# Will this change to a Trainium2 kernel pass its check?

The kernel runs 3 model parts in a row (stable3, qwenmoe, mobilellm) on the 8 cores of one Trainium2 chip. It is written with Tile and Bass and kept as a source tree under src/, which a build step joins into one file. The check builds it, runs it in the instruction-level simulator with the race detector on, and compares the outputs with a reference. The source before the change passes.

## The change

~~~diff
--- a/src/mobilellm/config.py
+++ b/src/mobilellm/config.py
@@ -36,5 +36,5 @@
         main, rest = w[:, 0:128].rearrange("r p n -> p r n"), w[:, 128:MINE]
         out.append(Load(f"mo_{name}", [128, TILES, 384], lambda t, main=main, rest=rest: [(t[:, 0:8, :], main), (t[:, 8, :], rest)]))
     wd = ins["mobilellm_w_down"].rearrange("(k p) n -> p k n", p=128)
-    return out + [Load("mo_down", [128, HID, D], lambda t: [(t[..., a:a + 384], wd[..., a:a + 384]) for a in (0, 384, 768)])]
+    return out + [Load("mo_down", [128, HID, D], lambda t: [(t[:], wd)])]
 
--- a/src/mobilellm/out.py
+++ b/src/mobilellm/out.py
@@ -2,7 +2,7 @@
 from src.common.lines import section
 from src.mobilellm.config import ROWS_MINE, SEQ, TILES
 OUT, SUM = 3, 4
-def run(kit, upto):
+def run(kit):
     nc, mem, stream = kit.nc, kit.mem, kit.stream
     pe, dve, freed = (kit.lines[n] for n in ("pe", "dve", "freed"))
     x2, pay, sq = mem["x2"], mem["pay"], mem["sq4"]
@@ -13,8 +13,6 @@
             for k in range(TILES):
                 mm = nc.tensor.matmul(mem.bank[OUT][:rows, 64 * i:64 * i + 48], lhsT=w[:, k, first:first + rows], rhs=mix[:, k],
                                       start=k == 0, stop=k == TILES - 1)
-                if i == k == 0:
-                    stream.issue(upto, hold=(pe, pe.inc(mm)))
         stream.free(mm, "mo_o")
         freed.wait(nc.vector, stream.count_of("mo_o"))
         for i, (first, rows) in enumerate(ROWS_MINE):
--- a/src/mobilellm/queries.py
+++ b/src/mobilellm/queries.py
@@ -3,7 +3,8 @@
 from src.common.kit import ACT, ALU, F32
 from src.common.products import fold
 from src.common.rms import inv_root
-from src.mobilellm.config import FLIP, NEW, QK, ROT, SEQ, SS, V
+from src.common.warm import warm
+from src.mobilellm.config import FLIP, NEW, QK, ROT, SCORES, SEQ, SS, V
 def add(kit):
     nc, mem, pe = kit.nc, kit.mem, kit.lines["pe"]
     gq, qk, sel = mem["gq"], mem["qk"], kit.c16["fold6"][:48, 0:32]
@@ -27,10 +28,13 @@
     for line, count in halves:
         line.wait(nc.tensor, count)
     op, ps = flip(kit, FLIP, [qk[:, 128 * j:128 * j + 128] for j in range(3)], 128)
-    [(_, flipped)] = deal(kit, [(pe, pe.inc(op), mem["qt"][:], ps[:, 0:384].rearrange("p (j c b) -> p j c b", j=3, c=4)[:, :, :, 0:SEQ])])
+    flips = pe.inc(op)
+    warm(kit, ROT, 1)
+    [(_, flipped)] = deal(kit, [(pe, flips, mem["qt"][:], ps[:, 0:384].rearrange("p (j c b) -> p j c b", j=3, c=4)[:, :, :, 0:SEQ])])
     dve.wait(nc.tensor, flipped)
     turned = pe.inc(nc.tensor.matmul(mem.bank[ROT][:, 0:72], lhsT=mem["turn"][:], rhs=mem["qt"][:].rearrange("p j c b -> p (j c b)"),
                                      start=True, stop=True))
+    warm(kit, SCORES, 2)
     rot = mem.bank[ROT][:, 0:72].rearrange("p (j c b) -> p j c b", j=3, c=4)
     shown = []
     for g, name in enumerate(("dve", "act")):
--- a/src/schedule.py
+++ b/src/schedule.py
@@ -42,7 +42,7 @@
     x.at("row parts").rows_to_owners((mem["got2"], mem["part2"], 0, 1152), (mem["got_o"], mem["part_o"], 0, 512))
 def third_layer(kit, mem, x):
     nc, outs = kit.nc, kit.outs
-    project.run(kit, "mo_up")
+    project.run(kit, "mo_down")
     x.at("qkv parts").sequences_to_owners(mem["gq"], mem["pq"])
     keys.run(kit)
     qwenmoe.rest(kit, (0,))
@@ -51,7 +51,7 @@
     qwenmoe.rest(kit, (1, 2))
     outputs.rows(kit, "y1a", "got2", 0, 3, 384, 1)
     outputs.rows(kit, "y0r", "got_o", 0, 1, 512, 7)
-    out.run(kit, "mo_down")
+    out.run(kit)
     x.at("h4").mine_to_all(mem["h4a"], mem["h4b"], mem["pay"], mem["ss_row"], mem["ss_all"])
     qwenmoe.rest(kit, (3,))
     mlp.run(kit)
~~~

## Review

The diff moves the issue point of mo_down from out.py to project.py through stream.issue, and adds warm calls in queries.py. This look asks where stream.issue, hold and warm are defined and called across src, starting from those names in the diff.

~~~text
$ grep -rnE 'stream\.(issue|free|need|take|count_of|wait|use)|def issue|def warm|warm\(|hold=|mo_down|mo_up' src
src/qwenmoe/down.py:23:        w = stream.wait(nc.tensor, load)
src/qwenmoe/down.py:35:                done += [(pe, pe.inc(mm))] if i < len(cols) - 1 else [(kit.lines["freed"], stream.count_of(load))]
src/qwenmoe/down.py:36:        stream.free(mm, load)
src/qwenmoe/experts.py:14:            w = stream.wait(nc.tensor, load)
src/qwenmoe/experts.py:19:            stream.free(mm, load)
src/qwenmoe/experts.py:33:    scaled_g = times_rows(gs, g, 3, [(dve, scaled), (dve, tmp_read), (freed, stream.count_of(f"qw_gate{e}1"))])
src/qwenmoe/experts.py:37:    waits = [(act, silued), (freed, stream.count_of(f"qw_up{e}1"))]
src/qwenmoe/layer.py:11:        kit.stream.issue(upto)
src/qwenmoe/layer.py:24:        warm(kit, 7, 2)
src/stable3/down.py:11:        w = stream.wait(nc.tensor, f"st_down{d}")
src/stable3/down.py:16:        stream.free(mms[-1], f"st_down{d}")
src/stable3/down.py:17:    return [(pe, pe.inc(mm)) for mm in mms[:3]] + [(kit.lines["freed"], stream.count_of("st_down4"))]
src/stable3/layer.py:15:        kit.stream.issue("st_down4")
src/stable3/layer.py:28:        kit.stream.issue(upto)
src/stable3/rest.py:15:        w = stream.wait(nc.tensor, "st_rest")
src/stable3/rest.py:20:        stream.free(mms[-1], "st_rest")
src/stable3/rest.py:21:        shown = deal(kit, [(freed, stream.count_of("st_rest"), mem["part_o"][:], ps)])
src/stable3/rest.py:22:        warm(kit, 0, 7)
src/stable3/gate_up.py:12:            w = stream.wait(nc.tensor, load)
src/stable3/gate_up.py:29:            stream.free(mm, load)
src/stable3/gate_up.py:37:        ready = silu(kit, part, mem.bank[GATE[bank]][:rows, cols], freed, stream.count_of("st_gate4"))
src/stable3/gate_up.py:38:        up = (kit.lines["pe"], up_done) if bank == 0 else (freed, stream.count_of("st_up4"))
src/mobilellm/config.py:39:    return out + [Load("mo_down", [128, HID, D], lambda t: [(t[..., a:a + 384], wd[..., a:a + 384]) for a in (0, 384, 768)])]
src/mobilellm/mlp.py:21:        w = stream.wait(nc.tensor, f"mo_{name}")
src/mobilellm/mlp.py:26:        stream.free(mm, f"mo_{name}")
src/mobilellm/mlp.py:37:                    (dve, at), (freed, stream.count_of(f"mo_{name}"))) for name, b in (("gate", GATE), ("up", UP))]
src/mobilellm/mlp.py:42:    w = stream.wait(nc.tensor, "mo_down")
src/mobilellm/mlp.py:48:        done.append((pe, pe.inc(mms[-1])) if c < 2 else (kit.lines["freed"], stream.count_of("mo_down")))
src/mobilellm/mlp.py:49:    stream.free(mms[-1], "mo_down")
src/mobilellm/mlp.py:54:        warm(kit, SPARE, 8)
src/mobilellm/mlp.py:57:        warm(kit, SPARE, 1)
src/mobilellm/project.py:27:    w = stream.wait(nc.tensor, "mo_qkv")
src/mobilellm/project.py:41:        done.append((pe, pe.inc(mms[-1])) if c < 4 else (kit.lines["freed"], stream.count_of("mo_qkv")))
src/mobilellm/project.py:42:    stream.free(mms[-1], "mo_qkv")
src/mobilellm/project.py:49:        stream.issue(upto, hold=(kit.lines["pe"], folded))
src/mobilellm/project.py:50:        warm(kit, SPARE, 3)
src/mobilellm/attend.py:7:    v = stream.wait(nc.tensor, "mo_v")
src/mobilellm/attend.py:23:    stream.free(mm, "mo_v")
src/mobilellm/attend.py:26:    done, out = (kit.lines["freed"], stream.count_of("mo_v")), []
src/mobilellm/softmax.py:14:    warm(kit, ROT, 5)
(54 lines in all)
~~~

The result places the stream calls: issue with hold at src/mobilellm/project.py:49, free and wait across the layers, but no definition of stream.issue or warm. This look asks which files define the stream class, the warm helper and the bank constants ROT, SCORES, FLIP and SPARE.

~~~text
$ grep -rnE 'def (issue|warm|wait|free|count_of|deal|flip)\(|Stream|^[A-Z0-9, _]*(ROT|SCORES|FLIP|SPARE|SS|NEW)\b[A-Z0-9, _]* = |class |import .*(ROT|SCORES|FLIP|SPARE|NEW)|\[(ROT|SCORES|FLIP|SPARE|NEW|SS)\]|(flip|warm)\(kit, ' src
src/qwenmoe/config.py:8:FOLD, SUM, FLIP = (0, 1), 2, (3, 4)
src/qwenmoe/layer.py:24:        warm(kit, 7, 2)
src/qwenmoe/head.py:6:from src.qwenmoe.config import FLIP, FOLD, SUM
src/qwenmoe/head.py:26:            op, ps = flip(kit, b, [h[:, 256 * c + j:256 * c + 256:2] for j in range(2)], 128)
src/stable3/norm.py:5:from src.stable3.config import CHUNKS, FLIP, J, VEC
src/stable3/norm.py:14:    op, ps = flip(kit, VEC, [mem["vec_in"][:, j:512:J] for j in range(J)], 10)
src/stable3/norm.py:47:        op, ps = flip(kit, FLIP[c % 4], [z[:, 512 * c + j:512 * c + 512:J] for j in range(J)], 96)
src/stable3/config.py:7:FLIP = (4, 5, 6, 7)
src/stable3/rest.py:22:        warm(kit, 0, 7)
src/mobilellm/queries.py:6:from src.mobilellm.config import FLIP, NEW, QK, ROT, SEQ, SS, V
src/mobilellm/queries.py:15:    nc.tensor.matmul(mem.bank[SS][:32, 0:1], lhsT=kit.c32["fold6"][:48, 0:32], rhs=squares, start=True, stop=True)
src/mobilellm/queries.py:16:    summed = pe.inc(nc.tensor.matmul(mem.bank[SS][:108, 1:2], lhsT=kit.c32["rows18"][:48, :], rhs=squares, start=True, stop=True))
src/mobilellm/queries.py:22:    inv_root(kit, st[:108, 47:48], mem.bank[SS][:108, 1:2], st[:108, 45:46], 1152)
src/mobilellm/queries.py:23:    return inv_root(kit, st[:32, 46:47], mem.bank[SS][:32, 0:1], st[:32, 44:45], 1152)
src/mobilellm/queries.py:29:    op, ps = flip(kit, FLIP, [qk[:, 128 * j:128 * j + 128] for j in range(3)], 128)
src/mobilellm/queries.py:32:    turned = pe.inc(nc.tensor.matmul(mem.bank[ROT][:, 0:72], lhsT=mem["turn"][:], rhs=mem["qt"][:].rearrange("p j c b -> p (j c b)"),
src/mobilellm/queries.py:34:    rot = mem.bank[ROT][:, 0:72].rearrange("p (j c b) -> p j c b", j=3, c=4)
src/mobilellm/config.py:7:NEW = 96
src/mobilellm/config.py:13:SPARE = 4
src/mobilellm/config.py:14:KEY_FLIP = (0, 1)
src/mobilellm/config.py:15:QK, V, SS, FLIP, ROT, SCORES, MIX, PN = (0, 3), 1, 2, 4, 7, 0, 2, 1
src/mobilellm/mlp.py:8:from src.mobilellm.config import D, HID, SPARE, TILES
src/mobilellm/mlp.py:54:        warm(kit, SPARE, 8)
src/mobilellm/mlp.py:57:        warm(kit, SPARE, 1)
src/mobilellm/project.py:6:from src.mobilellm.config import PROJECT, ROWS_MINE, SPARE, SQ, XT
src/mobilellm/project.py:50:        warm(kit, SPARE, 3)
src/mobilellm/attend.py:4:from src.mobilellm.config import E, FLIP, MIX, PAIRS, PN, QK, ROT, SCORES, SEQ, SS, V
src/mobilellm/softmax.py:5:from src.mobilellm.config import FLIP, KEYS, NEW, PAIRS, PN, ROT, SCORES, SEQ
src/mobilellm/softmax.py:11:        mm = nc.tensor.matmul(mem.bank[SCORES][:, 0:KEYS], lhsT=mem["sparse"][:, 128 * i:128 * i + 128], rhs=mem["kt"][:, i, 0:KEYS],
src/mobilellm/softmax.py:14:    warm(kit, ROT, 5)
src/mobilellm/softmax.py:18:    st, p, sc = mem["stat"], mem["p"], mem.bank[SCORES]
src/mobilellm/softmax.py:37:    op, ps = flip(kit, FLIP, [mem["pb"][:, (NEW + 1) * s:(NEW + 1) * s + 96] for s in range(2)], 108, 128)
src/mobilellm/keys.py:4:from src.mobilellm.config import E, KEY_FLIP, NEW, PAIRS
src/schedule.py:7:from src.common.stream import Stream
src/schedule.py:27:        kit.stream = Stream(kit, loads(ins))
src/common/flip.py:2:def flip(kit, bank, views, width, pitch=None):
src/common/evacuate.py:1:def deal(kit, jobs, order="dve act"):
src/common/products.py:6:class Spot:
src/common/warm.py:1:def warm(kit, bank, count):
src/common/kit.py:10:class Kit:
(53 lines in all)
~~~

The result places Stream in src/common/stream.py (imported at src/schedule.py:7), warm in src/common/warm.py:1, and gives QK = (0, 3), FLIP = 4, ROT = 7 and SCORES = 0 at src/mobilellm/config.py:15. This look asks how Stream issues loads, places them, waits on reuse and counts their arrival.

~~~text
$ cat -n src/common/stream.py | sed -n '1,70p'
1	from dataclasses import dataclass, field
2	from src.common.arena import RING, size_of
3	from src.common.kit import BF16
4	from src.common.lines import Line
5	SEMS = 16
6	@dataclass
7	class Load:
8	    name: str
9	    shape: list
10	    pieces: object
11	    tensor: object = None
12	    ready: int = 0
13	    line: object = None
14	    after: int = -1
15	    dmas: list = field(default_factory=list)
16	class Stream:
17	    def __init__(self, kit, loads):
18	        self.kit, self.loads, self.issued, self.released = kit, loads, 0, 0
19	        self.by_name = {ld.name: ld for ld in loads}
20	        self.lines = [Line(kit.tc, f"load{i}") for i in range(SEMS)]
21	        for line in self.lines:
22	            kit.lines[line.name] = line
23	        self.freed = kit.lines["freed"] = Line(kit.tc, "freed")
24	        self.plan()
25	    def plan(self):
26	        at, spans, counts = 0, [], [0] * SEMS
27	        for i, ld in enumerate(self.loads):
28	            n = size_of(ld.shape, BF16)
29	            if at + n > RING:
30	                at = 0
31	            ld.tensor = self.kit.mem.put(f"w{i}", ld.shape, BF16, self.kit.mem.ring_at + at)
32	            ld.after = max([i - SEMS] + [k for k, (a, b) in enumerate(spans) if a < at + n and at < b])
33	            spans.append((at, at + n))
34	            at += n
35	            ld.line, ld.dmas = self.lines[i % SEMS], ld.pieces(ld.tensor)
36	            counts[i % SEMS] += 16 * len(ld.dmas)
37	            ld.ready = counts[i % SEMS]
38	        for i in range(1, len(self.loads)):
39	            self.loads[i].after = max(self.loads[i].after, self.loads[i - 1].after)
40	    def issue(self, upto, hold=None):
41	        sync = self.kit.nc.sync
42	        if hold:
43	            hold[0].wait(sync, hold[1])
44	        last = self.loads.index(self.by_name[upto])
45	        while self.issued <= last:
46	            ld = self.loads[self.issued]
47	            if ld.after >= 0:
48	                self.freed.wait(sync, ld.after + 1)
49	            for dst, src in ld.dmas:
50	                count = ld.line.inc(sync.dma_start(out=dst, in_=src), 16)
51	            assert count == ld.ready
52	            self.issued += 1
53	    def wait(self, engine, name):
54	        ld = self.by_name[name]
55	        ld.line.wait(engine, ld.ready)
56	        return ld.tensor
57	    def free(self, inst, name):
58	        assert self.loads[self.released].name == name, (name, self.loads[self.released].name)
59	        self.released += 1
60	        self.freed.inc(inst)
61	    def count_of(self, name):
62	        return self.loads.index(self.by_name[name]) + 1
63	    def begin(self):
64	        self.first = self.released, self.issued
65	    def ends(self, sec):
66	        for i in range(self.first[0], self.released):
67	            sec.ends(self.freed, i + 1, self.loads[i].tensor)
68	        for ld in self.loads[max(self.released, self.first[1]):self.issued]:
69	            sec.ends(ld.line, ld.ready, ld.tensor)
~~~

Stream.issue puts each load on nc.sync, behind a freed wait of ld.after + 1 where ld.after is not negative (lines 47-50), with placement in a ring of RING bytes (lines 25-39), and ready counts 16 per piece. This look asks for the sizes and order of the mo_ loads, since config.py is changed by the diff.

~~~text
$ cat -n src/mobilellm/config.py | sed -n '1,40p'
1	from src.common.stream import Load
2	D, MINE = 1152, 144
3	SEQ, GROUPS, HEADS, E = 6, 6, 3, 64
4	PAIRS = SEQ * GROUPS // 2
5	PITCH = 134
6	KEYS = 193
7	NEW = 96
8	TILES = 9
9	HID = 3
10	ROWS_MINE = [(0, 128), (128, 16)]
11	PROJECT = (0, 1, 2, 3, 4)
12	XT, SQ = 7, 7
13	SPARE = 4
14	KEY_FLIP = (0, 1)
15	QK, V, SS, FLIP, ROT, SCORES, MIX, PN = (0, 3), 1, 2, 4, 7, 0, 2, 1
16	def loads_project(ins):
17	    def pieces(t):
18	        out = []
19	        for i, (first, rows) in enumerate(ROWS_MINE):
20	            at = 0
21	            for name, width in (("q", D), ("k", 384), ("v", 384)):
22	                out.append((t[:rows, i, at:at + width], ins[f"mobilellm_w_{name}"][first:first + rows, :]))
23	                at += width
24	        return out
25	    return [Load("mo_qkv", [128, 2, 1920], pieces)]
26	def loads_past(ins, name):
27	    src = ins[f"mobilellm_{name}_past"].rearrange("b g (p h) e -> p (b g) (h e)", h=2)
28	    return [Load(f"mo_{name}", [96, 36, 128], lambda t: [(t[:], src)])]
29	def loads_out(ins):
30	    src = ins["mobilellm_w_o"].rearrange("(k p) n -> p k n", p=128)
31	    return [Load("mo_o", [128, TILES, MINE], lambda t: [(t[:], src)])]
32	def loads_mlp(ins):
33	    out = []
34	    for name in ("gate", "up"):
35	        w = ins[f"mobilellm_w_{name}"].rearrange("(r f) n -> r f n", f=MINE)
36	        main, rest = w[:, 0:128].rearrange("r p n -> p r n"), w[:, 128:MINE]
37	        out.append(Load(f"mo_{name}", [128, TILES, 384], lambda t, main=main, rest=rest: [(t[:, 0:8, :], main), (t[:, 8, :], rest)]))
38	    wd = ins["mobilellm_w_down"].rearrange("(k p) n -> p k n", p=128)
39	    return out + [Load("mo_down", [128, HID, D], lambda t: [(t[..., a:a + 384], wd[..., a:a + 384]) for a in (0, 384, 768)])]
~~~

The stream lines read so far do not show what precedes and follows the issue at src/mobilellm/project.py:49, which now reaches mo_down. This look asks what the sync engine and the tensor engine do around that issue, and what the warm call there touches.

~~~text
$ cat -n src/mobilellm/project.py | sed -n '1,60p'
1	from src.common.evacuate import deal, ends
2	from src.common.kit import ALU, F32
3	from src.common.lines import section
4	from src.common.products import along
5	from src.common.warm import warm
6	from src.mobilellm.config import PROJECT, ROWS_MINE, SPARE, SQ, XT
7	def features(kit):
8	    nc, mem, pe, dve = kit.nc, kit.mem, kit.lines["pe"], kit.lines["dve"]
9	    xt, xg, sq = mem["xt"], mem["xg"], mem["sq3"]
10	    for i, (first, rows) in enumerate(ROWS_MINE):
11	        for r in range(8):
12	            mm = nc.tensor.matmul(mem.bank[XT][:rows, 64 * i:64 * i + 48], lhsT=mem["gotf"][:, r, first:first + rows],
13	                                  rhs=kit.c16["ident"][:48, 0:48], start=r == 0, stop=r == 7)
14	    folded = pe.inc(mm)
15	    pe.wait(nc.vector, folded)
16	    for i, (first, rows) in enumerate(ROWS_MINE):
17	        op = nc.vector.tensor_copy(out=xt[:rows, i, :], in_=mem.bank[XT][:rows, 64 * i:64 * i + 48])
18	    dve.wait(nc.vector, dve.inc(op))
19	    for i, (first, rows) in enumerate(ROWS_MINE):
20	        op = nc.vector.tensor_scalar(out=xg[:rows, i, :], in0=xt[:rows, i, :], scalar1=mem["ga"][:rows, i:i + 1], scalar2=None, op0=ALU.mult)
21	    scaled = dve.inc(op)
22	    for i, (first, rows) in enumerate(ROWS_MINE):
23	        op = nc.vector.tensor_tensor(out=sq[:rows, i, :], in0=xt[:rows, i, :], in1=xt[:rows, i, :], op=ALU.mult)
24	    return folded, scaled, dve.inc(op)
25	def products(kit, scaled, squared):
26	    nc, mem, pe, dve, stream = kit.nc, kit.mem, kit.lines["pe"], kit.lines["dve"], kit.stream
27	    w = stream.wait(nc.tensor, "mo_qkv")
28	    dve.wait(nc.tensor, scaled)
29	    done = []
30	    for c, b in enumerate(PROJECT):
31	        if c == 2:
32	            dve.wait(nc.tensor, squared)
33	            for i, (first, rows) in enumerate(ROWS_MINE):
34	                mms = along(kit, [mem.bank[SQ][:48, 0:1]], mem["sq3"][:rows, i, :], [kit.c32["ones"][:rows, 0:1]], i == 0, i == 1)
35	            summed = pe.inc(mms[-1])
36	        for i, (first, rows) in enumerate(ROWS_MINE):
37	            rhs = w[:rows, i, 384 * c:384 * c + 384]
38	            if c < 3:
39	                rhs = rhs.rearrange("p (g h e) -> p h g e", g=2, h=3)
40	            mms = along(kit, [mem.bank[b][:48, 0:384]], mem["xg"][:rows, i, :], [rhs], i == 0, i == 1)
41	        done.append((pe, pe.inc(mms[-1])) if c < 4 else (kit.lines["freed"], stream.count_of("mo_qkv")))
42	    stream.free(mms[-1], "mo_qkv")
43	    return done, (pe, summed)
44	def run(kit, upto):
45	    mem, stream = kit.mem, kit.stream
46	    pq = mem["pq"]
47	    with section(kit, "mo_project") as sec:
48	        folded, scaled, squared = features(kit)
49	        stream.issue(upto, hold=(kit.lines["pe"], folded))
50	        warm(kit, SPARE, 3)
51	        done, sums = products(kit, scaled, squared)
52	        jobs = [(*at, pq[:, 384 * c:384 * c + 384], mem.bank[b][:48, 0:384]) for c, (at, b) in enumerate(zip(done, PROJECT))]
53	        shown = deal(kit, jobs[:2])
54	        shown += deal(kit, [(*sums, pq[:, 1920:1922].bitcast(F32), mem.bank[SQ][:48, 0:1])])
55	        shown += deal(kit, jobs[2:])
56	        ends(sec, shown, *(mem[t] for t in ("gotf", "xt", "xg", "sq3", "pq", "ga", "gain2", "tab16", "tab32")),
57	             *(mem.bank[b] for b in (*PROJECT, XT)))
~~~

mo_down is a [128, 3, 1152] load; project.run now issues it on the sync engine before any of its own products (project.py:49), at a hold on the folded matmul. This look asks for the load list order behind the Stream and the stages around out.run, in src/schedule.py named by the diff.

~~~text
$ cat -n src/schedule.py | sed -n '1,65p'
1	from concourse.engine_type import EngineType
2	from src.common import consts, outputs, vectors
3	from src.common.arena import Arena
4	from src.common.exchange import Exchange, mine_pieces, row_pieces
5	from src.common.kit import Kit
6	from src.common.lines import Line
7	from src.common.stream import Stream
8	from src.mobilellm import attend, finish, keys, mlp, out, project
9	from src.mobilellm import config as mobilellm_config
10	from src.mobilellm.config import MINE
11	from src.qwenmoe import config as qwenmoe_config
12	from src.qwenmoe import head
13	from src.qwenmoe import layer as qwenmoe
14	from src.stable3 import config as stable3_config
15	from src.stable3 import layer as stable3
16	from src.stable3 import rest as stable3_rest
17	def loads(ins):
18	    b = qwenmoe_config.loads_down(ins, "b", qwenmoe_config.B)
19	    return (stable3_config.loads(ins) + qwenmoe_config.loads_in(ins) + qwenmoe_config.loads_down(ins, "a", qwenmoe_config.A)
20	            + stable3_rest.loads(ins) + mobilellm_config.loads_project(ins) + mobilellm_config.loads_past(ins, "k") + b[:1]
21	            + mobilellm_config.loads_past(ins, "v") + b[1:3] + mobilellm_config.loads_out(ins) + b[3:] + mobilellm_config.loads_mlp(ins))
22	def run(tc, ins, outs):
23	    kit = Kit(tc, ins, outs)
24	    mem = kit.mem = Arena(kit.nc)
25	    kit.lines = {name: Line(tc, name) for name in ("xin", "tab", "vin", "small", "place", "pe", "act", "dve", "pool")}
26	    with mem.stack, tc.manual_schedule(engines={EngineType.Pool, EngineType.SP}), Exchange(kit) as x:
27	        kit.stream = Stream(kit, loads(ins))
28	        consts.embed(kit)
29	        first_layer(kit, mem, x)
30	        second_layer(kit, mem, x)
31	        third_layer(kit, mem, x)
32	def first_layer(kit, mem, x):
33	    stable3.run(kit, "qw_up31")
34	    x.at("y0 parts").rows_to_owners((mem["got1"], mem["part1"], 0, 2048))
35	def second_layer(kit, mem, x):
36	    vectors.spread(kit)
37	    head.run(kit)
38	    x.at("h2").slots_to_all(mem["ht2"], mem["h2t"], mem["ss2_all"], mem["ss2_row"])
39	    qwenmoe.run(kit, "qw_down_b0")
40	    x.at("y1 parts").features_to_owners(mem["gotf"], mem["part2"], MINE, hold=True)
41	    stable3_rest.run(kit)
42	    x.at("row parts").rows_to_owners((mem["got2"], mem["part2"], 0, 1152), (mem["got_o"], mem["part_o"], 0, 512))
43	def third_layer(kit, mem, x):
44	    nc, outs = kit.nc, kit.outs
45	    project.run(kit, "mo_up")
46	    x.at("qkv parts").sequences_to_owners(mem["gq"], mem["pq"])
47	    keys.run(kit)
48	    qwenmoe.rest(kit, (0,))
49	    attend.run(kit)
50	    x.at("mix").slots_to_all(mem["mt_all"], mem["mt"])
51	    qwenmoe.rest(kit, (1, 2))
52	    outputs.rows(kit, "y1a", "got2", 0, 3, 384, 1)
53	    outputs.rows(kit, "y0r", "got_o", 0, 1, 512, 7)
54	    out.run(kit, "mo_down")
55	    x.at("h4").mine_to_all(mem["h4a"], mem["h4b"], mem["pay"], mem["ss_row"], mem["ss_all"])
56	    qwenmoe.rest(kit, (3,))
57	    mlp.run(kit)
58	    x.at("rest parts").rows_to_owners((mem["got2"], mem["part2"], 1152, 2048))
59	    x.at("rows").to_rank0(row_pieces(mem["out0"], mem["y0"], 4, 512) + row_pieces(mem["out0"], mem["y0r"], 1, 512, 2048)
60	                          + row_pieces(mem["out1"], mem["y1a"], 3, 384))
61	    x.at("mlp parts").features_to_owners(mem["got4"], mem["part4"], MINE)
62	    nc.sync.dma_start(out=outs[0][:, :], in_=mem["out0"][:])
63	    nc.sync.dma_start(out=outs[1][:, 0:1152], in_=mem["out1"][:])
64	    outputs.rows(kit, "y1b", "got2", 1152, 2, 448, 6)
65	    x.at("rest rows").to_rank0(row_pieces(mem["out1b"], mem["y1b"], 2, 448))
~~~

schedule.py lines 17-21 give the load order, ending with mo_o, b[3:] and the mlp loads; lines 45 and 54 hold the two issue points. Which other commands stand on the sync engine, how large is RING, and what are the qwen down loads and slices?

~~~text
$ grep -rnE 'nc\.sync|sync\.|RING|ring_at|Load\(|^(A|B|UP|DOWN)[A-Z_, ]* = |EngineType|nc\.gpsimd|def size_of|def section|def warm|\.issue\(|def loads' src
src/qwenmoe/config.py:13:A = [(0, 384), (384, 384), (768, 384)]
src/qwenmoe/config.py:14:B = [(1152, 448), (1600, 448)]
src/qwenmoe/config.py:15:DOWN_A, DOWN_B = (4, 5, 6), (5, 6)
src/qwenmoe/config.py:18:def loads_in(ins):
src/qwenmoe/config.py:25:                out.append(Load(f"qw_{name}{e}{h}", [128, STEP, J * F], lambda t, src=src: [(t[:], src)]))
src/qwenmoe/config.py:27:def loads_down(ins, part, cols):
src/qwenmoe/config.py:36:        out.append(Load(f"qw_down_{part}{e}", [128, 3, end - first], pieces))
src/qwenmoe/layer.py:10:            sec.ends(lines["pool"], lines["pool"].inc(nc.gpsimd.memset(mem[name][:], 0.0)), mem[name])
src/qwenmoe/layer.py:11:        kit.stream.issue(upto)
src/stable3/config.py:9:DOWN = (4, 5, 6, 7)
src/stable3/config.py:11:DOWN_LOADS = [(0, 1), (2, 3), (4,), (5,), (6,)]
src/stable3/config.py:12:def loads(ins):
src/stable3/config.py:17:            out.append(Load(f"st_{name}{c}", [128, J * F], lambda t, w=w: [(t[:], w)]))
src/stable3/config.py:22:        out.append(Load(f"st_down{d}", [rows, len(tiles), MAIN], lambda t, src=src: [(t[:], src)]))
src/stable3/layer.py:8:        kit.x_ready = lines["xin"].inc(nc.sync.dma_start(out=mem["x_all"][:], in_=kit.ins["stable3_x"][:, :]), 16)
src/stable3/layer.py:9:        lines["tab"].inc(nc.sync.dma_start(out=mem["tab32"][:, 0:MAIN_W], in_=kit.tables[0][:, :]), 16)
src/stable3/layer.py:14:        pool.wait(nc.gpsimd, pool.inc(nc.gpsimd.memset(mem["minus_half"][:], -0.5)))
src/stable3/layer.py:15:        kit.stream.issue("st_down4")
src/stable3/layer.py:20:            sec.ends(pool, pool.inc(nc.gpsimd.memset(mem[name][:], 0.0)), mem[name])
src/stable3/layer.py:28:        kit.stream.issue(upto)
src/stable3/rest.py:7:BANK = 3
src/stable3/rest.py:8:def loads(ins):
src/stable3/rest.py:11:    return [Load("st_rest", [128, 7, 512], lambda t: [(t[:, 0:6, :], src), (t[:96, 6, :], wd[768:864, MAIN:])])]
src/mobilellm/config.py:16:def loads_project(ins):
src/mobilellm/config.py:25:    return [Load("mo_qkv", [128, 2, 1920], pieces)]
src/mobilellm/config.py:26:def loads_past(ins, name):
src/mobilellm/config.py:28:    return [Load(f"mo_{name}", [96, 36, 128], lambda t: [(t[:], src)])]
src/mobilellm/config.py:29:def loads_out(ins):
src/mobilellm/config.py:31:    return [Load("mo_o", [128, TILES, MINE], lambda t: [(t[:], src)])]
src/mobilellm/config.py:32:def loads_mlp(ins):
src/mobilellm/config.py:37:        out.append(Load(f"mo_{name}", [128, TILES, 384], lambda t, main=main, rest=rest: [(t[:, 0:8, :], main), (t[:, 8, :], rest)]))
src/mobilellm/config.py:39:    return out + [Load("mo_down", [128, HID, D], lambda t: [(t[..., a:a + 384], wd[..., a:a + 384]) for a in (0, 384, 768)])]
src/mobilellm/project.py:49:        stream.issue(upto, hold=(kit.lines["pe"], folded))
src/mobilellm/out.py:17:                    stream.issue(upto, hold=(pe, pe.inc(mm)))
src/schedule.py:1:from concourse.engine_type import EngineType
src/schedule.py:17:def loads(ins):
src/schedule.py:26:    with mem.stack, tc.manual_schedule(engines={EngineType.Pool, EngineType.SP}), Exchange(kit) as x:
src/schedule.py:62:    nc.sync.dma_start(out=outs[0][:, :], in_=mem["out0"][:])
src/schedule.py:63:    nc.sync.dma_start(out=outs[1][:, 0:1152], in_=mem["out1"][:])
src/schedule.py:68:    nc.sync.dma_start(out=outs[1][:, 1152:], in_=mem["out1b"][:])
(64 lines in all)
~~~

The list was cut at 40 lines: no RING, warm or section line was shown, and sync entries in src/common stay unseen. Hazards: warm(ROT) over bank 7, warm(SCORES) over bank 0 against QK readers, mo_down's ring bytes, its freed wait blocking sync, its count. Who reads banks 0 and 7 before the warm calls in queries.py?

~~~text
$ cat -n src/mobilellm/queries.py | sed -n '1,60p'
1	from src.common.evacuate import deal
2	from src.common.flip import flip
3	from src.common.kit import ACT, ALU, F32
4	from src.common.products import fold
5	from src.common.rms import inv_root
6	from src.mobilellm.config import FLIP, NEW, QK, ROT, SEQ, SS, V
7	def add(kit):
8	    nc, mem, pe = kit.nc, kit.mem, kit.lines["pe"]
9	    gq, qk, sel = mem["gq"], mem["qk"], kit.c16["fold6"][:48, 0:32]
10	    jobs = []
11	    for half, b in enumerate(QK):
12	        mm = fold(kit, mem.bank[b], sel, [gq[:, 384 * c + 192 * half:384 * c + 192 * half + 192] for c in range(4)], 192)
13	        jobs.append((pe, pe.inc(mm), qk[:, 192 * half:192 * half + 192], mem.bank[b][:, 0:192]))
14	    squares = gq[:, 1920:1922].bitcast(F32)
15	    nc.tensor.matmul(mem.bank[SS][:32, 0:1], lhsT=kit.c32["fold6"][:48, 0:32], rhs=squares, start=True, stop=True)
16	    summed = pe.inc(nc.tensor.matmul(mem.bank[SS][:108, 1:2], lhsT=kit.c32["rows18"][:48, :], rhs=squares, start=True, stop=True))
17	    v_folded = pe.inc(nc.tensor.matmul(mem.bank[V][0:32, 0:384], lhsT=sel, rhs=gq[:, 1536:1920], start=True, stop=True))
18	    return deal(kit, jobs), summed, v_folded
19	def scales(kit, summed):
20	    nc, mem, st = kit.nc, kit.mem, kit.mem["stat"]
21	    kit.lines["pe"].wait(nc.vector, summed)
22	    inv_root(kit, st[:108, 47:48], mem.bank[SS][:108, 1:2], st[:108, 45:46], 1152)
23	    return inv_root(kit, st[:32, 46:47], mem.bank[SS][:32, 0:1], st[:32, 44:45], 1152)
24	def rotate(kit, halves):
25	    nc, mem, pe, dve = kit.nc, kit.mem, kit.lines["pe"], kit.lines["dve"]
26	    qk = mem["qk"]
27	    for line, count in halves:
28	        line.wait(nc.tensor, count)
29	    op, ps = flip(kit, FLIP, [qk[:, 128 * j:128 * j + 128] for j in range(3)], 128)
30	    [(_, flipped)] = deal(kit, [(pe, pe.inc(op), mem["qt"][:], ps[:, 0:384].rearrange("p (j c b) -> p j c b", j=3, c=4)[:, :, :, 0:SEQ])])
31	    dve.wait(nc.tensor, flipped)
32	    turned = pe.inc(nc.tensor.matmul(mem.bank[ROT][:, 0:72], lhsT=mem["turn"][:], rhs=mem["qt"][:].rearrange("p j c b -> p (j c b)"),
33	                                     start=True, stop=True))
34	    rot = mem.bank[ROT][:, 0:72].rearrange("p (j c b) -> p j c b", j=3, c=4)
35	    shown = []
36	    for g, name in enumerate(("dve", "act")):
37	        rows = slice(64 * g, 64 * g + 64)
38	        sparse = mem["sparse"][rows].rearrange("p (b m w) -> p b m w", b=SEQ, m=3)[:, :, :, 3 * g:3 * g + 3]
39	        new = mem["kt"][rows].rearrange("p (b m) s -> p b m s", b=SEQ)[:, :, :, NEW]
40	        shown += deal(kit, [(pe, turned, sparse, rot[rows, :, 0:3, :].rearrange("p h m b -> p b m h")),
41	                            (pe, turned, new, rot[rows, :, 3, :].rearrange("p m b -> p b m"))], name)
42	    return shown
43	def late(kit, rooted, v_folded):
44	    nc, mem, st, pool = kit.nc, kit.mem, kit.mem["stat"], kit.lines["pool"]
45	    pool.wait(nc.vector, rooted)
46	    scale = kit.lines["dve"].inc(nc.vector.tensor_scalar(out=st[:108, 48:49], in0=st[:108, 47:48], scalar1=0.125, scalar2=None, op0=ALU.mult))
47	    pool.wait(nc.scalar, rooted)
48	    kit.lines["pe"].wait(nc.scalar, v_folded)
49	    kit.lines["act"].inc(nc.scalar.activation(out=mem["v_new"][:], in_=mem.bank[V][0:32, 0:384], func=ACT.Copy, scale=st[0:32, 46:47]))
50	    return scale
~~~

The previous lines left open who calls add and the query functions, and what the tensor engine waited for before them. This look follows attend.run from src/schedule.py:49 and asks about the order of bank 0 and bank 7 readers against the new warm calls.

~~~text
$ cat -n src/mobilellm/attend.py | sed -n '1,60p'
1	from src.common.evacuate import deal, ends
2	from src.common.lines import section
3	from src.mobilellm import queries, softmax
4	from src.mobilellm.config import E, FLIP, MIX, PAIRS, PN, QK, ROT, SCORES, SEQ, SS, V
5	def mix(kit, shown):
6	    nc, mem, stream = kit.nc, kit.mem, kit.stream
7	    v = stream.wait(nc.tensor, "mo_v")
8	    shown[0][0].wait(nc.tensor, shown[0][1])
9	    ps = mem.bank[MIX]
10	    for i in range(PAIRS):
11	        for g in range(2):
12	            for s in range(2):
13	                nc.tensor.matmul(ps[64 * g:64 * g + 64, 3 * i:3 * i + 3], lhsT=v[:, 2 * i + g, E * s:E * s + E],
14	                                 rhs=mem["pt"][:, s, 6 * i + 3 * g:6 * i + 3 * g + 3], start=i == 0 and s == 0, stop=False,
15	                                 skip_group_check=True, tile_position=(0, 64 * g))
16	    shown[1][0].wait(nc.tensor, shown[1][1])
17	    pn = mem["pn"][:].rearrange("c (b g h) -> c g b h", b=SEQ, g=6)
18	    cols = ps[:, 0:54].rearrange("p (b m h) -> p m b h", b=SEQ, m=3)
19	    for n in range(6):
20	        m, g = divmod(n, 2)
21	        mm = nc.tensor.matmul(cols[64 * g:64 * g + 64, m], lhsT=mem["v_new"][:SEQ, E * n:E * n + E], rhs=pn[:, n], start=False, stop=n >= 4,
22	                              skip_group_check=True, tile_position=(0, 64 * g))
23	    stream.free(mm, "mo_v")
24	    cols = ps[:, 0:54].rearrange("p (b m h) -> p m h b", b=SEQ, m=3)
25	    tiles = mem["mt"][:].rearrange("p (m k) b -> p m k b", m=3)
26	    done, out = (kit.lines["freed"], stream.count_of("mo_v")), []
27	    for g, name in enumerate(("dve", "act")):
28	        here, there = slice(64 * g, 64 * g + 64), slice(64 - 64 * g, 128 - 64 * g)
29	        out += deal(kit, [(*done, tiles[here, :, g:g + 2, :], cols[here, :, 0:3:2, :]), (*done, tiles[there, :, 2 * g, :], cols[here, :, 1, :])], name)
30	    return out
31	def run(kit):
32	    mem = kit.mem
33	    with section(kit, "mo_attend") as sec:
34	        halves, summed, v_folded = queries.add(kit)
35	        rooted = queries.scales(kit, summed)
36	        ready = queries.rotate(kit, halves)
37	        scale = queries.late(kit, rooted, v_folded)
38	        scored = softmax.scores(kit, ready)
39	        shown = softmax.turn(kit, *softmax.probabilities(kit, scored, scale))
40	        names = ("gq", "stat", "qk", "v_new", "qt", "turn", "sparse", "kt", "p", "pb", "pt", "dg", "pn", "mt", "gain2", "tab16", "tab32", "minus_half")
41	        ends(sec, mix(kit, shown), *(mem[t] for t in names), *(mem.bank[b] for b in {*QK, V, SS, FLIP, ROT, SCORES, MIX, PN}))
~~~

queries.py lines 27-28 make the tensor engine wait on both QK copies of banks 0 and 3 before the flip, so warm(SCORES) follows them; bank 7's earlier users are set by sections, not yet read. What are RING, the warm matmul and the sync commands of src/common?

~~~text
$ grep -rnE 'sync|RING|EngineType|SP\b|warm|nc\.tensor\.matmul|size_of|ring_at|queue|dma_start|with section|remote|hold' src/common
src/common/products.py:4:        mm = kit.nc.tensor.matmul(spot.ap, lhsT=w, rhs=tokens, start=first and spot.opens, stop=last, skip_group_check=True)
src/common/products.py:10:    return [kit.nc.tensor.matmul(out, lhsT=hidden, rhs=row, start=start, stop=stop, skip_group_check=True) for out, row in zip(outs, rows)]
src/common/products.py:14:        mm = kit.nc.tensor.matmul(bank[32 * n:32 * n + 32, 0:width], lhsT=sel, rhs=part, start=opens, stop=True, tile_position=(0, 32 * n))
src/common/warm.py:1:def warm(kit, bank, count):
src/common/warm.py:3:        kit.nc.tensor.matmul(kit.mem.bank[bank][:], lhsT=kit.c16["ident"], rhs=kit.mem["gain2"][:], start=True, stop=True)
src/common/outputs.py:6:    with section(kit, f"rows_{name}") as sec:
src/common/arena.py:33:RING = 111 * 1024
src/common/arena.py:34:def size_of(shape, dtype):
src/common/arena.py:46:            at += size_of(shape, dtype)
src/common/arena.py:50:            at += max(offset + size_of(shape, dtype) for offset, shape, dtype in uses.values())
src/common/arena.py:51:        self.ring_at = at
src/common/arena.py:52:        self.total = at + RING
src/common/stream.py:2:from src.common.arena import RING, size_of
src/common/stream.py:28:            n = size_of(ld.shape, BF16)
src/common/stream.py:29:            if at + n > RING:
src/common/stream.py:31:            ld.tensor = self.kit.mem.put(f"w{i}", ld.shape, BF16, self.kit.mem.ring_at + at)
src/common/stream.py:40:    def issue(self, upto, hold=None):
src/common/stream.py:41:        sync = self.kit.nc.sync
src/common/stream.py:42:        if hold:
src/common/stream.py:43:            hold[0].wait(sync, hold[1])
src/common/stream.py:48:                self.freed.wait(sync, ld.after + 1)
src/common/stream.py:50:                count = ld.line.inc(sync.dma_start(out=dst, in_=src), 16)
src/common/vectors.py:17:        small.inc(nc.scalar.dma_start(out=dst, in_=src), 16)
src/common/vectors.py:25:        op = nc.gpsimd.dma_start(out=mem["place32"][32 * n:32 * n + 12, n, :], in_=kit.tables[2][:, ds(42 - core * 6, 96)])
src/common/vectors.py:31:    with section(kit, "vectors") as sec:
src/common/vectors.py:33:        first = pe.inc(nc.tensor.matmul(bank[SPREAD][:], lhsT=c16["spread4"][:4, :], rhs=rows[0:4, 0:512], start=True, stop=True))
src/common/vectors.py:38:                nc.tensor.matmul(bank[TURN][:n, 64 + 2 * v + i:65 + 2 * v + i], lhsT=rows[0:1, at:at + n], rhs=one, start=True, stop=True)
src/common/vectors.py:39:        second = pe.inc(nc.tensor.matmul(bank[TURN][:, 0:64], lhsT=c16["ones"][0:1, :], rhs=rows[0:1, 800:864], start=True, stop=True))
src/common/vectors.py:41:            mm = nc.tensor.matmul(bank[GATES][:, 96 * e:96 * e + 96], lhsT=mem["gates_in"][:, e:e + 1].broadcast_to([96, 128]),
src/common/exchange.py:2:from concourse.engine_type import EngineType
src/common/exchange.py:25:        return self.cc.remote_dma_broadcast_einops(dst, src, remote_sem=self.came, **pattern)
src/common/exchange.py:26:    def expect(self, count, hold=False):
src/common/exchange.py:27:        self.cc.wait_inc(self.came, count, acquire=[t[:] for t in self.tensors], block_collective=hold)
src/common/exchange.py:35:    def features_to_owners(self, dst, src, width, hold=False):
src/common/exchange.py:36:        self.expect(self.broadcast(dst[:], src[0:48, 0:CORES * width], rearrange="R q (S n) -> S q R n", sizes={"n": width}), hold)
src/common/exchange.py:51:        for arm in self.kit.tc.SwitchCoreId([EngineType.Pool], n=128):
src/common/exchange.py:58:            self.cc.remote_dma_fused([bass.RemoteDMATransfer(pieces=hand, dma_engine_mask=1 << e) for e, hand in zip(engines, hands)])
~~~

The attend section declares bank 7 through ROT in its ends at attend.py:41, and project declares XT at project.py:57. This look asks what section in src/common/lines.py, imported at attend.py:2, does.

~~~text
$ cat -n src/common/lines.py | sed -n '1,80p'
1	from contextlib import contextmanager
2	class Line:
3	    def __init__(self, tc, name):
4	        self.sem = tc.alloc_semaphore(name)
5	        self.name = name
6	        self.total = 0
7	        self.entry = 0
8	    def inc(self, inst, n=1):
9	        inst.then_inc(self.sem, n)
10	        self.total += n
11	        return self.total
12	    def wait(self, engine, count):
13	        engine.wait_ge(self.sem, max(0, count - self.entry))
14	class Section:
15	    def __init__(self):
16	        self.done = {}
17	    def ends(self, line, count, *tensors):
18	        self.done.setdefault((line.sem, count - line.entry), []).extend(t[:] for t in tensors)
19	@contextmanager
20	def section(kit, name):
21	    for line in kit.lines.values():
22	        line.entry = line.total
23	    kit.stream.begin()
24	    sec = Section()
25	    with kit.tc.tile_critical(name=name, done=sec.done):
26	        yield sec
27	        kit.stream.ends(sec)
28	        for line in kit.lines.values():
29	            if line.total > line.entry:
30	                sec.done.setdefault((line.sem, line.total - line.entry), [])
~~~

lines.py 12-30 makes waits relative to each section's entry, so in project's section a freed wait beyond mo_qkv has no increment there; warm.py:3 writes a whole bank and reads gain2, listed at attend.py:40. RING is 113664 bytes. Which sizes of the earlier loads place mo_down, and which load does it overwrite?

~~~text
$ grep -rnE '^[A-Z][A-Z0-9_, ]* = |for .*(name|half|DOWN_LOADS|EXPERTS|range\((2|3|4|5)\)).* in .*:$|for (e|h|c|d|tiles|first).* in .*(range|enumerate|\().*:$|Load\(|rows = |first, end =|rows, |return out|end = ' src
src/qwenmoe/down.py:9:            end = min(first + width, (a // 512 + 1) * 512)
src/qwenmoe/down.py:12:    return out
src/qwenmoe/down.py:28:            rows = [w[:HID[m], m, cols[i][0] - base:cols[i][0] - base + cols[i][1]] for i in blocks]
src/qwenmoe/down.py:29:            return along(kit, outs, mem["hid2"][:HID[m], 3 * e + m, :], rows, False, stop)
src/qwenmoe/experts.py:4:PARTS = ((128, 0, 192), (96, 192, 288))
src/qwenmoe/experts.py:10:    for name, bank in (("gate", GATE[e % 2]), ("up", UP[e % 2])):
src/qwenmoe/experts.py:11:        spots = [Spot(mem.bank[bank], rows, 96 * m) for m, rows in enumerate(HID)]
src/qwenmoe/experts.py:12:        for h in range(HALVES):
src/qwenmoe/experts.py:15:            for c in range(STEP * h, STEP * h + STEP):
src/qwenmoe/experts.py:27:        for rows, a, b in PARTS:
src/qwenmoe/experts.py:29:            tiles = [t[:rows, a:b].rearrange("p (n t) -> p n t", n=n) for t in (out, left)]
src/qwenmoe/experts.py:30:            count = times(kit, *tiles, r[:rows, row:row + 1, :].broadcast_to([rows, n, 96]), *waits)
src/qwenmoe/experts.py:35:    for rows, a, b in PARTS:
src/qwenmoe/experts.py:36:        silued = silu(kit, s[:rows, a:b], gs[:rows, a:b], dve, scaled_g)
src/qwenmoe/experts.py:38:    for rows, a, b in PARTS:
src/qwenmoe/experts.py:39:        read_u = times(kit, tmp[:rows, a:b], s[:rows, a:b], u[:rows, a:b], *waits)
src/qwenmoe/config.py:2:D, F = 2048, 352
src/qwenmoe/config.py:3:EXPERTS = 4
src/qwenmoe/config.py:4:J = 2
src/qwenmoe/config.py:5:TILES = 16
src/qwenmoe/config.py:6:CHUNKS = TILES // J
src/qwenmoe/config.py:7:HID = [128, 128, 96]
src/qwenmoe/config.py:8:FOLD, SUM, FLIP = (0, 1), 2, (3, 4)
src/qwenmoe/config.py:9:SCALE = 7
src/qwenmoe/config.py:10:GATE, UP = (0, 2), (1, 3)
src/qwenmoe/config.py:11:HALVES = 2
src/qwenmoe/config.py:12:STEP = CHUNKS // HALVES
src/qwenmoe/config.py:13:A = [(0, 384), (384, 384), (768, 384)]
src/qwenmoe/config.py:14:B = [(1152, 448), (1600, 448)]
src/qwenmoe/config.py:15:DOWN_A, DOWN_B = (4, 5, 6), (5, 6)
src/qwenmoe/config.py:20:    for e in range(EXPERTS):
src/qwenmoe/config.py:21:        for name in ("gate", "up"):
src/qwenmoe/config.py:23:            for h in range(HALVES):
src/qwenmoe/config.py:25:                out.append(Load(f"qw_{name}{e}{h}", [128, STEP, J * F], lambda t, src=src: [(t[:], src)]))
src/qwenmoe/config.py:26:    return out
src/qwenmoe/config.py:28:    first, end = cols[0][0], cols[-1][0] + cols[-1][1]
src/qwenmoe/config.py:31:    for e in range(EXPERTS):
src/qwenmoe/config.py:36:        out.append(Load(f"qw_down_{part}{e}", [128, 3, end - first], pieces))
src/qwenmoe/config.py:37:    return out
src/qwenmoe/layer.py:9:        for name in ("sparse", "kt"):
(181 lines in all)
~~~

The lines gave qwen loads of 4*704*2 = 5632 and 3*1152*2 = 6912 bytes; stable3's J and F were not shown, so the exact ring start is likely, not proven. The index bound needs no sizes. Open points are the stable3 sizes, the deal and tile_critical internals and softmax's waits. Does the changed kernel pass the check?

## Verdict

1. The change issues mo_down as one DMA in project's section instead of three in out's, drops out's pe increment, and adds warm matmuls on banks 7 and 0.
2. Count: stream.py:35-37 derives ready from the pieces, so 16 replaces 48 consistently. The removed pe increment fed the removed hold.
3. Sync blocking: waits are relative to section entry (lines.py:13), so an overlap with mo_qkv's successors would wait for an increment that project's section does not make. With RING 113664 and likely stable3 sizes (10*6912 + 28672 = 97792), two 5632-byte qwen loads follow, 14 wrap to 0, four of 6912 and st_rest of 7168 end at 113664, and mo_qkv restarts at 0. mo_down then lies at 64032-70944, over qwen gate/up loads. The i-16 bound is the last qwen input load, 11 mo and b loads plus st_rest and four a loads back. Those are freed before project, so sync does not block. The stable3 sizes remain unread.
4. Arrival: lines.py:27 and stream.py:68-69 attach mo_down's completion to project's section for mlp's later read.
5. Bank 0: queries.py:27-28 waits for both QK copies before the flip, so warm(SCORES) follows them; scores then overwrite on the same engine.
6. Bank 7: warm(ROT) precedes turned on the same engine; attend.py:41 lists bank 7 and line 40 gain2. Section entry waits are likely, not read.
7. The weightiest risk, the sync wait, comes out harmless.

Forecast: passes.

## The check

~~~text
tile_stack_stable3_qwenmoe_mobilellm.py: 38 modules, 1341 lines
Relative error of output 0 in the simulator: 3.066e-03
Relative error of output 1 in the simulator: 4.715e-03
Relative error of output 2 in the simulator: 6.189e-03
1 passed
~~~

## What the pass rests on

The check passed, which answers the question of the verdict. The order on bank 0 rests on queries.py:28-29, where the tensor engine waits on the halves before warm(SCORES). What does deal, imported at queries.py:1 from src/common/evacuate.py, return, and which engine copies each half out of its bank?

~~~text
$ cat -n src/common/evacuate.py | sed -n '1,30p'
1	def deal(kit, jobs, order="dve act"):
2	    nc = kit.nc
3	    engines = {"dve": (nc.vector, nc.vector.tensor_copy), "act": (nc.scalar, nc.scalar.copy)}
4	    names, out = order.split(), []
5	    for i, (line, count, dst, src) in enumerate(jobs):
6	        name = names[i % len(names)]
7	        eng, copy = engines[name]
8	        line.wait(eng, count)
9	        out.append((kit.lines[name], kit.lines[name].inc(copy(out=dst, in_=src))))
10	    return out
11	def ends(sec, shown, *tensors):
12	    last = {}
13	    for line, count in shown:
14	        last[line] = max(count, last.get(line, 0))
15	    for line, count in last.items():
16	        for t in tensors:
17	            sec.ends(line, count, t)
~~~

Still unread is the new form of rotate as it stands in the changed tree. Which exact lines hold the halves wait and the two warm calls in src/mobilellm/queries.py?

~~~text
$ cat -n src/mobilellm/queries.py | sed -n '24,40p'
24	    return inv_root(kit, st[:32, 46:47], mem.bank[SS][:32, 0:1], st[:32, 44:45], 1152)
25	def rotate(kit, halves):
26	    nc, mem, pe, dve = kit.nc, kit.mem, kit.lines["pe"], kit.lines["dve"]
27	    qk = mem["qk"]
28	    for line, count in halves:
29	        line.wait(nc.tensor, count)
30	    op, ps = flip(kit, FLIP, [qk[:, 128 * j:128 * j + 128] for j in range(3)], 128)
31	    flips = pe.inc(op)
32	    warm(kit, ROT, 1)
33	    [(_, flipped)] = deal(kit, [(pe, flips, mem["qt"][:], ps[:, 0:384].rearrange("p (j c b) -> p j c b", j=3, c=4)[:, :, :, 0:SEQ])])
34	    dve.wait(nc.tensor, flipped)
35	    turned = pe.inc(nc.tensor.matmul(mem.bank[ROT][:, 0:72], lhsT=mem["turn"][:], rhs=mem["qt"][:].rearrange("p j c b -> p (j c b)"),
36	                                     start=True, stop=True))
37	    warm(kit, SCORES, 2)
38	    rot = mem.bank[ROT][:, 0:72].rearrange("p (j c b) -> p j c b", j=3, c=4)
39	    shown = []
40	    for g, name in enumerate(("dve", "act")):
~~~

evacuate.py:5-9 shows that deal makes job 0 a vector copy and job 1 a scalar copy, each returning its own count; rotate waits on both at lines 28-29, and warm(SCORES) is at line 37. If the two warm matmuls run before that wait and nothing else moves, is bank 0 still read in time?

The waits at queries.py:28-29 keep the tensor engine behind the copies of the QK banks. SCORES is bank 0, the first QK bank, and warm.py:3 writes a whole bank. With the two warm matmuls ahead of those waits, the tensor engine writes bank 0 after the folds without waiting for the vector copy of columns 0-192 into qk. The flip keeps its waits; the two warm matmuls lose their place behind them. The kernel should fail on the unordered write and read of bank 0.

~~~diff
--- a/src/mobilellm/queries.py
+++ b/src/mobilellm/queries.py
@@ -25,6 +25,7 @@
 def rotate(kit, halves):
     nc, mem, pe, dve = kit.nc, kit.mem, kit.lines["pe"], kit.lines["dve"]
     qk = mem["qk"]
+    warm(kit, SCORES, 2)
     for line, count in halves:
         line.wait(nc.tensor, count)
     op, ps = flip(kit, FLIP, [qk[:, 128 * j:128 * j + 128] for j in range(3)], 128)
@@ -34,7 +35,6 @@
     dve.wait(nc.tensor, flipped)
     turned = pe.inc(nc.tensor.matmul(mem.bank[ROT][:, 0:72], lhsT=mem["turn"][:], rhs=mem["qt"][:].rearrange("p j c b -> p (j c b)"),
                                      start=True, stop=True))
-    warm(kit, SCORES, 2)
     rot = mem.bank[ROT][:, 0:72].rearrange("p (j c b) -> p j c b", j=3, c=4)
     shown = []
     for g, name in enumerate(("dve", "act")):
~~~

A PSUM bank conflict is likely on PSUM bank 0, between the vector engine's copy of the first QK half and the warm matmul's write on the tensor engine.

~~~text
tile_stack_stable3_qwenmoe_mobilellm.py: 38 modules, 1341 lines
E   concourse.bass_interp.WorkerRaceCondition: Worker process crashed during simulation: 3 (exit code 1), 4 (exit code 1), 5 (exit code 1), 7 (exit code 1)
E   Worker 3 raised bass_rust.PsumBankConflict: PSUM bank conflict (core 2): PE WRITE(bank0) and the earlier DVE READ(bank0) both use PSUM bank 0, partitions 0-31, and nothing orders them: the earlier instruction is DVE instruction #86 and engine PE is only synchronized with DVE instructions through #85. Two engines may not access one 2048-byte PSUM bank within the same 32-partition quadrant at the same time, reads included and whether or not their bytes overlap (here partitions 0-127 on DVE and 0-127 on PE): the bank is one single-ported RAM per partition and the hardware does not arbitrate. On trn2 the NEFF runs to completion and NRT reports TRAINIUM_NC_ERROR_TYPE_PSUM_COLLISION (NRT_EXEC_COMPLETED_WITH_ERR, code 1004), a colliding read can return corrupted data and a colliding Activation or DVE write is mostly dropped; measured for every pairing of a PE write, an Activation read or write and a DVE read or write in one block, clean across quadrants and across banks. Order the two with a semaphore wait, or put them on different banks. (neuron-cc's scheduler fences such pairs, in a p
E   Prior Instruction I-1718 : DVE TensorCopy wait:S[act]>=31 out=[dt.bfloat16@timed_kernel/qk_126_set:[[384, 128], [1, 192]]] in=[dt.float32@bank0_set:[[512, 128], [1, 192]]]  update:S[dve]++1 layer=timed_kernel
E   Current Instruction I-1728 :  PE Matmult out=[dt.float32@bank0_set:[[512, 128], [1, 512]]] in=[dt.bfloat16@timed_kernel/gain2_106_set:[[512, 128], [1, 512]], dt.bfloat16@timed_kernel/tab16_95_set:[[1106, 128], [1, 128]]] start_tensor_calc=True stop_tensor_calc=True tile_size=(128, 128) tile_position=(0, 0)  layer=timed_kernel
E   Prior READ AP: PhysicalAccessPattern(ap=[[512, 128], [1, 192]], offset=0, dtype=dt.float32, dynamic_ap_info=None, memref='bank0', memsetref='bank0_set', shape_register=None, bass_ap=None)
E   Current WRITE AP: PhysicalAccessPattern(ap=[[512, 128], [1, 512]], offset=0, dtype=dt.float32, dynamic_ap_info=None, memref='bank0', memsetref='bank0_set', shape_register=None, bass_ap=None)
E   Prior Instruction Traceback:
E     File "test_sim_stack_stable3_qwenmoe_mobilellm.py", line 1161, in test_tile_stack_stable3_qwenmoe_mobilellm
E       _rtest()
E     File "test_sim_stack_stable3_qwenmoe_mobilellm.py", line 867, in test_tile_stack_stable3_qwenmoe_mobilellm
E       _ret = tile_stack_stable3_qwenmoe_mobilellm_kernel(tc, ins, outs)
E     File "src/main.py:6, in tile_stack_stable3_qwenmoe_mobilellm_kernel
E       schedule__run(tc, ins, outs)
E     File "src/schedule.py:31, in schedule__run
E       schedule__third_layer(kit, mem, x)
E     File "src/schedule.py:49, in schedule__third_layer
E       mobilellm_attend__run(kit)
E     File "src/mobilellm/attend.py:34, in mobilellm_attend__run
E       halves, summed, v_folded = mobilellm_queries__add(kit)
E     File "src/mobilellm/queries.py:19, in mobilellm_queries__add
E       return common_evacuate__deal(kit, jobs), summed, v_folded
E     File "src/common/evacuate.py:9, in common_evacuate__deal
E       out.append((kit.lines[name], kit.lines[name].inc(copy(out=dst, in_=src))))
E   Current Instruction Traceback:
E     File "test_sim_stack_stable3_qwenmoe_mobilellm.py", line 1161, in test_tile_stack_stable3_qwenmoe_mobilellm
E       _rtest()
E     File "test_sim_stack_stable3_qwenmoe_mobilellm.py", line 867, in test_tile_stack_stable3_qwenmoe_mobilellm
E       _ret = tile_stack_stable3_qwenmoe_mobilellm_kernel(tc, ins, outs)
E     File "src/main.py:6, in tile_stack_stable3_qwenmoe_mobilellm_kernel
E       schedule__run(tc, ins, outs)
E     File "src/schedule.py:31, in schedule__run
E       schedule__third_layer(kit, mem, x)
E     File "src/schedule.py:49, in schedule__third_layer
E       mobilellm_attend__run(kit)
E     File "src/mobilellm/attend.py:36, in mobilellm_attend__run
E       ready = mobilellm_queries__rotate(kit, halves)
E     File "src/mobilellm/queries.py:28, in mobilellm_queries__rotate
E       common_warm__warm(kit, mobilellm_config__SCORES, 2)
E     File "src/common/warm.py:3, in common_warm__warm
E       kit.nc.tensor.matmul(kit.mem.bank[bank][:], lhsT=kit.c16["ident"], rhs=kit.mem["gain2"][:], start=True, stop=True)
E   (The other workers' errors are in this exception's `raised`, and on stderr.)
1 failed
~~~

## Why

In src/mobilellm/queries.py, rotate makes the tensor engine wait on both counts in halves before the flip, and the changed source puts warm(kit, SCORES, 2) later on that engine; that order passed. SCORES is bank 0, also the first QK bank, which the vector engine copies into qk. Moving that warm call ahead of the waits failed: worker 3 raised PsumBankConflict, with nothing ordering warm's write to bank 0 after DVE instruction #86, that copy's read. The runs do not isolate the earlier mo_down issue, its single DMA, the dropped pe increment or warm(ROT).

In these runs, tensor-engine writes reusing bank 0 after the QK folds held when they followed the waits on the QK copies, and failed when warm's writes stood ahead of those waits.

Read before the verdict: src/common/stream.py:1-70, src/mobilellm/config.py:1-40, src/mobilellm/project.py:1-60, src/schedule.py:1-65, src/mobilellm/queries.py:1-60, src/mobilellm/attend.py:1-60, src/common/lines.py:1-80.
